# Will this change to a Trainium2 kernel pass its check?

The kernel runs 3 model parts in a row (whispe, codegen350, persimmon) on the 8 cores of one Trainium2 chip. It is written with Tile and Bass and kept as a source tree under src/, which a build step joins into one file. The check builds it, runs it in the instruction-level simulator with the race detector on, and compares the outputs with a reference. The source before the change passes.

## The change

~~~diff
--- a/src/codegen350/attend.py
+++ b/src/codegen350/attend.py
@@ -1,12 +1,11 @@
 from src.codegen350.config import TOKENS
 from src.common.attention import Attention
 from src.common.types import ALU
-BANKS = {"s": (4, 5), "st": (4, 5), "av": 6, "row": 6}
 def prepare(k):
     for x in "qkv":
         k.take(f"c.{x}")
     k.live["c.p"] = None
-    k.live["c.att"] = Attention(k, "c", TOKENS, True, BANKS)
+    k.live["c.att"] = Attention(k, "c", TOKENS, True)
     k["c.att"].prepare()
 def maxima(k, c, fill):
     a = k["c.att"]
--- a/src/codegen350/down.py
+++ b/src/codegen350/down.py
@@ -1,8 +1,9 @@
+from src.common.banks import PLAN
 from src.common.finish import send_partial
-def run(k, j, bank):
+def run(k, j):
     part = k.take(f"c.part{j}")
     hid, mix, at = k[f"c.hid{j // 2}"], k[f"c.mix{j // 2}"], j % 2
     pairs = [(mix, k["c.wo"])] + [(hid[:, m, :], k["c.wdn"][:, m, :]) for m in range(4)]
-    k.pipeline.run("c_down", [mix, k["c.wo"], hid, k["c.wdn"]], [(bank, pairs, at, part)])
+    k.pipeline.run("c_down", [mix, k["c.wo"], hid, k["c.wdn"]], [(PLAN["c.down"][j], pairs, at, part)])
     send_partial(k, k["e.got"][:, 1024 * j : 1024 * (j + 1)], part[:])
 
--- a/src/codegen350/rotary.py
+++ b/src/codegen350/rotary.py
@@ -1,4 +1,5 @@
 from src.codegen350.config import ROTARY, TILES
+from src.common.banks import PLAN
 from src.common.types import ALU, PARTS
 def load(k):
     angle = k.take("c.angle")
@@ -13,7 +14,7 @@
                 at = slice(head + odd, head + 2 * ROTARY, 2)
                 nc.gpsimd.tensor_copy(out=wide[:, i, :, at], in_=angle[:, i])
     for i, x in enumerate(("cos", "sin")):
-        ps = k.banks.bf16("c_angle", 6 + i, [PARTS, TILES, PARTS])
+        ps = k.banks.bf16("c_angle", PLAN["w.angle"] + i, [PARTS, TILES, PARTS])
         for j in range(TILES):
             nc.tensor.transpose(ps[:, j, :], wide[:, i, j, :], k.consts.ident[:])
         nc.vector.tensor_copy(out=k.take(f"c.{x}")[:], in_=ps[:].rearrange("p a b -> p (a b)"))
--- a/src/common/attention.py
+++ b/src/common/attention.py
@@ -1,10 +1,11 @@
+from src.common.banks import PLAN
 from src.common.types import ACT, ALU, AXIS, BF16, F32, PARTS
 HEAD = 64
 SCALE = 0.125
 CHUNK = 256
 class Attention:
-    def __init__(self, k, tag, tokens, causal, banks):
-        self.k, self.tag, self.tokens, self.causal, self.banks = k, tag, tokens, causal, dict(banks)
+    def __init__(self, k, tag, tokens, causal):
+        self.k, self.tag, self.tokens, self.causal, self.banks = k, tag, tokens, causal, PLAN[f"{tag}.attend"]
         self.q, self.kk, self.v, self.p = (k[f"{tag}.{x}"] for x in "qkvp")
         self.wide = 2 if tokens > 512 else 1
         self.turns = {"s": 0, "st": 0}
--- a/src/common/banks.py
+++ b/src/common/banks.py
@@ -1,6 +1,17 @@
 from src.common.types import BF16, F32, PARTS
 BANK = 2048
 WIDE = 512
+PLAN = {
+    "w.turn": (4, 5, 6, 7), "w.k": 0, "w.q": 2, "w.v": (6, 7),
+    "w.attend": {"s": (0, 2), "st": (4, 5), "av": 6, "row": 7},
+    "w.angle": 6, "w.warm": 5, "p.row": 6,
+    "w.out": (2, 0), "w.turn2": (4, 2),
+    "w.up": (2, 2), "w.down": (2, 4, 0, 2), "w.total": (0, 0), "w.down_trail": (2, 4),
+    "c.turn": 2, "c.project": 3, "c.swap": 3, "c.values": 5, "p.column": 5,
+    "c.up": (0, 2), "c.attend": {"s": (4, 5), "st": (4, 5), "av": 6, "row": 6},
+    "c.down": (4, 2, 0, 2), "c.total": (0, 6),
+    "p.turn": 4, "p.up": 0, "p.down": (4, 6, 0, 2), "p.total": (4, 6),
+}
 class Banks:
     def __init__(self, pool):
         self.pool = pool
--- a/src/common/finish.py
+++ b/src/common/finish.py
@@ -6,14 +6,15 @@
 def send_partial(k, got, part, after=None):
     k.exchange.scatter(got, part, "R (S t) c -> S (R t) c", after)
 def reduce_rows(k, pair, parts, rows, bias, residuals, at=0):
-    nc, sel = k.nc, k.consts.select
-    for n, ps in enumerate(pair):
-        wide, out = slice(512 * n, 512 * (n + 1)), ps[rows, 0, :]
+    nc, sel, last = k.nc, k.consts.select, len(parts) - 1
+    halves = [(slice(512 * n, 512 * (n + 1)), ps[rows, 0, :]) for n, ps in enumerate(pair)]
+    for wide, out in halves:
         add_row(k, out, bias, slice(at + wide.start, at + wide.stop), start=True, stop=False)
         for one in residuals:
             nc.tensor.matmul(out, lhsT=k.consts.ident[:, rows], rhs=one[:, wide], start=False, stop=False)
-        for i, (j, got) in enumerate(parts):
-            nc.tensor.matmul(out, lhsT=sel[:, j, rows], rhs=got[:, wide], start=False, stop=i == len(parts) - 1)
+    for i, (j, got) in enumerate(parts):
+        for wide, out in halves:
+            nc.tensor.matmul(out, lhsT=sel[:, j, rows], rhs=got[:, wide], start=False, stop=i == last)
 def collect(k, box, rows):
     k.exchange.gather(box[:, :, :], rows, "R p c -> S R p c")
 def copy_rows(k, out, pair, rows):
--- a/src/common/kit.py
+++ b/src/common/kit.py
@@ -11,6 +11,7 @@
     stream: object = None
     exchange: object = None
     pipeline: object = None
+    fold: object = None
     consts: object = None
     live: dict = field(default_factory=dict)
     def take(self, name):
--- a/src/persimmon/down.py
+++ b/src/persimmon/down.py
@@ -1,16 +1,15 @@
+from src.common.banks import PLAN
 from src.common.finish import send_partial
 from src.persimmon.config import FIRST_COLUMN, TILES
-BANKS = (4, 6, 0, 2)
 TURNS = [(j, half) for half in range(2) for j in range(TILES)]
-def run(k, turns):
+def run(k):
     jobs = []
-    for turn in turns:
-        j, half = TURNS[turn]
+    for turn, (j, half) in enumerate(TURNS):
         cols = slice(1024 * half, 1024 * (half + 1))
         pairs = [(k[f"p.hid{m // 4}"][:, m % 4, :], k[f"p.wdn{m // 2}"][:, m % 2, cols]) for m in range(8)]
-        jobs.append((BANKS[turn], pairs, j, k.take(f"p.part{turn}")))
+        jobs.append((PLAN["p.down"][turn], pairs, j, k.take(f"p.part{turn}")))
     k.pipeline.run("p_down", [k["p.hid0"], k["p.hid1"], *(k[f"p.wdn{i}"] for i in range(4))], jobs)
-    for turn in turns:
+    for turn in range(len(TURNS)):
         at = FIRST_COLUMN + 1024 * turn
         send_partial(k, k["e.got"][:, at : at + 1024], k[f"p.part{turn}"][:])
 
--- a/src/persimmon/ffn_up.py
+++ b/src/persimmon/ffn_up.py
@@ -1,3 +1,4 @@
+from src.common.banks import PLAN
 from src.common.landing import hidden
 from src.common.params import tall_columns
 from src.common.types import ACT, ALU, PARTS, SLICE
@@ -9,7 +10,7 @@
     nc, z, split = k.nc, hidden(k, "e.h1", 32), "p (s j t) -> p s j t"
     relu, hid = k.take("p.relu"), [k.take(f"p.hid{i}") for i in range(2)]
     for first in range(0, 8, 4):
-        ps = [k.banks.f32("p_up", first // 2 + i) for i in range(2)]
+        ps = [k.banks.f32("p_up", PLAN["p.up"] + first // 2 + i) for i in range(2)]
         at = [ps[i // 2][:, 0, 256 * (i % 2) : 256 * (i % 2 + 1)] for i in range(4)]
         for kb in range(8):
             for i in range(4):
--- a/src/persimmon/finish.py
+++ b/src/persimmon/finish.py
@@ -1,3 +1,4 @@
+from src.common.banks import PLAN
 from src.common.finish import collect, copy_rows, reduce_rows, store
 from src.common.landing import partial
 from src.common.params import row
@@ -6,7 +7,7 @@
     row(k, "p.bdn", k.ins["persimmon_b_down"], group)
 def run(k, half):
     y = k.live.get("p.y") or k.take("p.y")
-    cols, pair = slice(1024 * half, 1024 * (half + 1)), k.banks.pair("p_sum", 4 + 2 * half)
+    cols, pair = slice(1024 * half, 1024 * (half + 1)), k.banks.pair("p_sum", PLAN["p.total"][half])
     parts = [(FIRST + i, partial(k, "e.got", FIRST_COLUMN + 1024 * (TILES * half + i), 1024)) for i in range(TILES)]
     reduce_rows(k, pair, parts, ROWS, "p.bdn", (k["c.y"],), cols.start)
     copy_rows(k, y[:, cols], pair, ROWS)
--- a/src/persimmon/fold.py
+++ b/src/persimmon/fold.py
@@ -30,7 +30,10 @@
             )
         k.live["p.bias"] = k.small.tile([PARTS, BLOCKS], F32, name="p_bias", bufs=1)
         nc.vector.tensor_tensor(out=k["p.bias"][:], in0=ps[:, 0, :BLOCKS], in1=k["p.bup"][:], op=ALU.add)
-def weights(k, fb):
+def weights(k, blocks):
+    for fb in blocks:
+        _weights(k, fb)
+def _weights(k, fb):
     one, two, part = block(k, 0, fb), block(k, 1, fb), k["p.scaled"]
     gains = [k["p.gm32"][:, half, fb : fb + 1] for half in range(HALVES)]
     k.nc.scalar.activation(out=part[:, fb % 2, :], in_=two, func=ACT.Copy, scale=gains[1])
--- a/src/schedule.py
+++ b/src/schedule.py
@@ -8,6 +8,7 @@
 from src.codegen350 import qkv as c_qkv
 from src.codegen350 import rotary as c_rotary
 from src.common import landing
+from src.common.banks import PLAN
 from src.common.norms import EXP_SET
 from src.common.transpose import warm
 from src.persimmon import down as p_down
@@ -50,9 +51,6 @@
     w_attend.prepare(k)
     k.take_rows("w.xl", w.MINE)
     k.consts.late()
-def fold_weights(k, blocks):
-    for fb in blocks:
-        p_fold.weights(k, fb)
 def nothing():
     pass
 def run(k):
@@ -66,89 +64,94 @@
     c_rotary.tables(k)
     p_norm.widen(k)
     w_out.prepare(k)
-    fold = p_fold.Fold(k, 6)
-    warm(k, 5, 3)
-    fold.step(4)
-    w_out.project(k, w.LEAD, 2)
+    k.fold = p_fold.Fold(k, PLAN["p.row"])
+    warm(k, PLAN["w.warm"], 3)
+    k.fold.step(4)
+    first_feed_forward(k)
+    second_layer(k)
+    third_layer(k)
+def first_feed_forward(k):
+    fold, (out_lead, out_trail), (turn_lead, turn_trail) = k.fold, PLAN["w.out"], PLAN["w.turn2"]
+    w_out.project(k, w.LEAD, out_lead)
     fold.step(10)
     w_out.measure(k, w.LEAD)
-    w_out.send(k, w.LEAD, 4, "e.h0", "w.hl0")
+    w_out.send(k, w.LEAD, turn_lead, "e.h0", "w.hl0")
     w_out.keep(k, w.LEAD)
-    w_out.project(k, w.TRAIL, 0)
+    w_out.project(k, w.TRAIL, out_trail)
     fold.step(10)
     w_out.measure(k, w.TRAIL)
-    lead = w_up.start(k, w.LEAD, "e.h0", 2, 2)
+    lead, trail = (w_up.start(k, *x) for x in ((w.LEAD, "e.h0", PLAN["w.up"][0], 2), (w.TRAIL, "e.h1", PLAN["w.up"][1], 4)))
     lead.step(16)
     lead.store()
     lead.step(8)
-    w_out.send(k, w.TRAIL, 2, "e.h1", "w.hl1", shared=False)
+    w_out.send(k, w.TRAIL, turn_trail, "e.h1", "w.hl1", shared=False)
     lead.run()
+    k.stream.run_behind(p_plan.DOWN_LOADS[:2], k["w.arrived0"])
+    w_down.run(k, LEAD, PLAN["w.down"])
     w_out.keep(k, w.TRAIL)
-    k.take("p.scaled")
-    k.stream.run_behind(p_plan.DOWN_LOADS[:2], k["w.arrived0"])
-    w_down.run(k, LEAD, (0, 2, 4, 0))
     for j in LEAD:
         w_down.send(k, j)
-    trail = w_up.start(k, w.TRAIL, "e.h1", 2, 4)
     trail.step(32)
-    fold_weights(k, range(2, 6))
+    k.take("p.scaled")
+    p_fold.weights(k, range(2, 6))
     trail.store()
     k.nc.scalar.preload_act_table_set(EXP_SET)
     k.take_rows("w.y", w.MINE)
-    w_hand.total(k, w.LEAD, LEAD, 0)
+    w_hand.total(k, w.LEAD, LEAD, PLAN["w.total"][0])
     c_norm.norm(k)
-    w_down.run(k, TRAIL, (2, 4))
-    c_norm.send(k, 2)
-    fold_weights(k, (6, 7, 0))
+    w_down.run(k, TRAIL, PLAN["w.down_trail"])
+    c_norm.send(k, PLAN["c.turn"])
+def second_layer(k):
+    fold = k.fold
+    p_fold.weights(k, (6, 7, 0))
     w_hand.store(k, w.LEAD)
     c_attend.prepare(k)
     k.take_rows("c.y", c.MINE.stop)
     fold.step(8)
-    fold.turn(5)
-    warm(k, 5, 2)
-    c_qkv.project(k, 3)
+    fold.turn(PLAN["p.column"])
+    warm(k, PLAN["w.warm"], 2)
+    c_qkv.project(k, PLAN["c.project"])
     k.stream.run_behind(p_plan.DOWN_LOADS[2:], k["c.arrived"])
     for j in TRAIL:
         w_down.send(k, j, k["c.arrived"])
     w_hand.to_rank0(k, w.LEAD)
     w_hand.to_output(k, w.LEAD, LEAD)
-    lead, trail = c_up.start(k, c.LEAD, 0), c_up.start(k, c.TRAIL, 2)
+    lead, trail = (c_up.start(k, rows, bank) for rows, bank in zip((c.LEAD, c.TRAIL), PLAN["c.up"]))
     lead.step(4)
-    c_qkv.turns(k, 3, lambda: lead.step(10))
-    c_qkv.values(k, 5)
+    c_qkv.turns(k, PLAN["c.swap"], lambda: lead.step(10))
+    c_qkv.values(k, PLAN["c.values"])
     c_attend.maxima(k, 1, lambda: lead.step(4))
-    lead.step(32)
-    c_attend.weights(k, 1, lambda: trail.step(6))
+    c_attend.weights(k, 1, lambda: trail.step(3))
     c_attend.values(k, 1)
     trail.step(32)
     lead.store()
     trail.store()
     k.nc.scalar.preload_act_table_set(EXP_SET)
     c_attend.maxima(k, 0, nothing)
-    c_down.run(k, 2, 0)
+    c_down.run(k, 2)
     c_attend.weights(k, 0, nothing)
-    c_down.run(k, 3, 2)
+    c_down.run(k, 3)
     c_attend.values(k, 0)
-    w_hand.total(k, w.TRAIL, TRAIL, 0)
+    w_hand.total(k, w.TRAIL, TRAIL, PLAN["w.total"][1])
     w_hand.store(k, w.TRAIL)
-    c_down.run(k, 0, 4)
-    fold_weights(k, (1,))
+    c_down.run(k, 0)
+    p_fold.weights(k, (1,))
     w_hand.to_rank0(k, w.TRAIL)
-    c_hand.total(k, c.LEAD, C_LEAD, 0)
+    c_hand.total(k, c.LEAD, C_LEAD, PLAN["c.total"][0])
+def third_layer(k):
     p_norm.norm(k)
-    c_down.run(k, 1, 2)
-    p_norm.send(k, 4)
+    c_down.run(k, 1)
+    p_norm.send(k, PLAN["p.turn"])
     c_hand.store(k, c.LEAD)
     c_hand.to_rank0(k, c.LEAD)
     p_up.run(k)
-    c_hand.total(k, c.TRAIL, C_TRAIL, 6)
+    c_hand.total(k, c.TRAIL, C_TRAIL, PLAN["c.total"][1])
     c_hand.store(k, c.TRAIL)
     c_hand.to_rank0(k, c.TRAIL)
     w_hand.to_output(k, w.TRAIL, TRAIL, k["p.arrived"])
     c_hand.to_output(k, c.LEAD, C_LEAD, k["p.arrived"])
     c_hand.to_output(k, c.TRAIL, C_TRAIL)
-    p_down.run(k, range(3))
-    p_finish.run(k, 0)
-    p_down.run(k, range(3, 4))
-    p_finish.run(k, 1)
+    p_down.run(k)
+    for half in range(2):
+        p_finish.run(k, half)
 
--- a/src/whispe/attend.py
+++ b/src/whispe/attend.py
@@ -1,14 +1,14 @@
 from src.common.attention import Attention
+from src.common.banks import PLAN
 from src.common.landing import mixed
 from src.common.types import ALU
 from src.whispe import qkv
 from src.whispe.config import LEAD, TOKENS, TRAIL
-BANKS = {"s": (0, 2), "st": (4, 5), "av": 6, "row": 7}
 def prepare(k):
     for x in "qkv":
         k.take(f"w.{x}")
     k.take("w.p")
-    k.live["w.att"] = Attention(k, "w", TOKENS, False, BANKS)
+    k.live["w.att"] = Attention(k, "w", TOKENS, False)
     k["w.att"].prepare()
 def owners(k, c):
     lead = c < 2
@@ -44,7 +44,7 @@
         elif kind == "s":
             a.scores(2 * c + n // 2, n % 2)
         elif kind == "v":
-            qkv.values(k, n, 7 if n == 1 else 6)
+            qkv.values(k, n, PLAN["w.v"][n == 1])
         elif kind == "m":
             a.max_row(c)
         elif kind == "f":
--- a/src/whispe/norm_in.py
+++ b/src/whispe/norm_in.py
@@ -1,3 +1,4 @@
+from src.common.banks import PLAN
 from src.common.norms import CHUNK, gain_bias, inverse_deviation, moments_act, moments_dve, shift_scale
 from src.common.params import columns
 from src.common.transpose import BLOCKS, turn, warm
@@ -25,7 +26,7 @@
         shift_scale(k, x, x, mv, rstd, i, ALL)
 def turn_block(k, half, fb, engine):
     x, h, cols = k["w.x"], k["w.h"], slice(half * HALF, (half + 1) * HALF)
-    ps = k.banks.f32("w_turn", 4 + fb % 4)
+    ps = k.banks.f32("w_turn", PLAN["w.turn"][fb % 4])
     for i in range(3):
         turn(k, ps[:, 0, i * PARTS : (i + 1) * PARTS], x[:, 3 * half + i, :], ALL, fb)
     gain_bias(k, h[:, fb, cols], ps[:, 0, :HALF], k["w.ga"][:, fb : fb + 1], k["w.ba"][:, fb : fb + 1], engine)
@@ -40,7 +41,7 @@
 def run(k, then):
     k.take("w.h")
     k.take("w.junk")
-    warm(k, 0, 34)
+    warm(k, PLAN["w.k"], 34)
     first, mv0 = measure(k, 0)
     apply(k, first, mv0, inverse_deviation(k, mv0, ALL))
     second, mv1 = measure(k, 1)
--- a/src/whispe/qkv.py
+++ b/src/whispe/qkv.py
@@ -1,3 +1,4 @@
+from src.common.banks import PLAN
 from src.common.params import add_row, row, tall_columns
 from src.common.types import ACT, ALU, PARTS
 HALF = 384
@@ -10,9 +11,9 @@
         self.k, self.ps = k, {}
     def step(self, half, kb):
         k, cols = self.k, slice(half * HALF, (half + 1) * HALF)
-        for i, x in enumerate("kq"):
+        for x in "kq":
             if kb == 0:
-                self.ps[x] = k.banks.f32(f"w_{x}", half + 2 * i)
+                self.ps[x] = k.banks.f32(f"w_{x}", PLAN[f"w.{x}"] + half)
             ps = self.ps[x][:, 0, :HALF]
             k.nc.tensor.matmul(ps, lhsT=k[f"w.w{x}"][:, kb, :], rhs=k["w.h"][:, kb, cols], start=kb == 0, stop=kb == 7)
             if kb == 7:
~~~

## Review

The diff moves PSUM bank numbers into PLAN in src/common/banks.py and reorders calls in src/schedule.py. How does the Banks class place a tile from a bank number, and what makes a later tile on the same bank wait for an earlier one?

~~~text
$ cat -n src/common/banks.py | sed -n '1,60p'
1	from src.common.types import BF16, F32, PARTS
2	BANK = 2048
3	WIDE = 512
4	class Banks:
5	    def __init__(self, pool):
6	        self.pool = pool
7	    def f32(self, name, bank, count=1, parts=PARTS):
8	        assert 0 <= bank and bank + count <= 8
9	        return self.pool.tile([parts, count, WIDE], F32, offset=bank * BANK, name=name)
10	    def pair(self, name, bank):
11	        return [self.f32(f"{name}{n}", bank + n) for n in range(2)]
12	    def bf16(self, name, bank, shape):
13	        return self.pool.tile(list(shape), BF16, offset=bank * BANK, name=name)
~~~

Lines 7 to 13 place each tile at bank times 2048 bytes in one pool; those lines do not show what makes a later tile wait. The diff reorders src/schedule.py, so what is the old order of calls there?

~~~text
$ cat -n src/schedule.py | sed -n '24,103p'
24	from src.whispe import norm_in as w_norm
25	from src.whispe import out_proj as w_out
26	from src.whispe import plan as w_plan
27	from src.whispe import qkv as w_qkv
28	STAGES = (
29	    "start", "w.norm", "w.qkv", "w.attend", "w.out", "w.up", "w.down", "w.hand", "c.norm", "w.late", "c.qkv", 
30	    "c.attend", "c.up", "c.down", "w.last", "c.hand", "p.norm", "c.late", "p.up", "p.down", "p.finish", "end",
31	)
32	LEAD, TRAIL = range(4), range(4, 6)
33	C_LEAD, C_TRAIL = range(2, 4), range(2)
34	def shards():
35	    return {**w_plan.SHARDS, **c_plan.SHARDS, **p_plan.SHARDS}
36	def buffers(tables):
37	    weights = [*w_plan.WEIGHTS, *c_plan.WEIGHTS, *p_plan.WEIGHTS]
38	    return [*tables, *landing.BUFFERS, *weights, *w_plan.WORK, *c_plan.WORK, *p_plan.WORK]
39	def load(k):
40	    group = []
41	    w_norm.load(k)
42	    for one in (w_qkv.load, w_out.load, w_hand.load, c_norm.load, c_hand.load, p_finish.load):
43	        one(k, group)
44	    k.nc.scalar.preload_act_table_set(EXP_SET)
45	    k.stream.run(w_plan.LOADS[:3])
46	    k.stream.small(k.nc.sync, group)
47	    k.stream.run(w_plan.LOADS[3:] + c_plan.LOADS)
48	    for one in (w_up.load, c_up.load, p_up.load):
49	        one(k)
50	    w_attend.prepare(k)
51	    k.take_rows("w.xl", w.MINE)
52	    k.consts.late()
53	def fold_weights(k, blocks):
54	    for fb in blocks:
55	        p_fold.weights(k, fb)
56	def nothing():
57	    pass
58	def run(k):
59	    w_norm.run(k, w_qkv.Projections(k).step)
60	    k.stream.run(p_plan.UP_LOADS)
61	    k.local_rows(k["w.xl"], k.ins["whispe_x"], w.TILES)
62	    c_rotary.load(k)
63	    p_norm.load(k)
64	    w_attend.run(k)
65	    k.consts.selectors()
66	    c_rotary.tables(k)
67	    p_norm.widen(k)
68	    w_out.prepare(k)
69	    fold = p_fold.Fold(k, 6)
70	    warm(k, 5, 3)
71	    fold.step(4)
72	    w_out.project(k, w.LEAD, 2)
73	    fold.step(10)
74	    w_out.measure(k, w.LEAD)
75	    w_out.send(k, w.LEAD, 4, "e.h0", "w.hl0")
76	    w_out.keep(k, w.LEAD)
77	    w_out.project(k, w.TRAIL, 0)
78	    fold.step(10)
79	    w_out.measure(k, w.TRAIL)
80	    lead = w_up.start(k, w.LEAD, "e.h0", 2, 2)
81	    lead.step(16)
82	    lead.store()
83	    lead.step(8)
84	    w_out.send(k, w.TRAIL, 2, "e.h1", "w.hl1", shared=False)
85	    lead.run()
86	    w_out.keep(k, w.TRAIL)
87	    k.take("p.scaled")
88	    k.stream.run_behind(p_plan.DOWN_LOADS[:2], k["w.arrived0"])
89	    w_down.run(k, LEAD, (0, 2, 4, 0))
90	    for j in LEAD:
91	        w_down.send(k, j)
92	    trail = w_up.start(k, w.TRAIL, "e.h1", 2, 4)
93	    trail.step(32)
94	    fold_weights(k, range(2, 6))
95	    trail.store()
96	    k.nc.scalar.preload_act_table_set(EXP_SET)
97	    k.take_rows("w.y", w.MINE)
98	    w_hand.total(k, w.LEAD, LEAD, 0)
99	    c_norm.norm(k)
100	    w_down.run(k, TRAIL, (2, 4))
101	    c_norm.send(k, 2)
102	    fold_weights(k, (6, 7, 0))
103	    w_hand.store(k, w.LEAD)
~~~

Which callers across src/ take banks or pipelines, and at which lines?

~~~text
$ grep -rnE 'banks\.|pipeline|class |def (start|step|store|run|send|keep|measure|project)' src
src/main.py:10:from src.common.pipeline import Pipeline
src/main.py:28:        k.stream, k.pipeline = Stream(k), Pipeline(k)
src/schedule.py:58:def run(k):
src/common/transpose.py:8:        ps = k.banks.f32(name, bank + half)
src/common/transpose.py:16:    ps = k.banks.f32("warm", bank)
src/common/kit.py:3:class Kit:
src/common/kit.py:13:    pipeline: object = None
src/common/arena.py:6:class Buffer:
src/common/arena.py:35:class Arena:
src/common/banks.py:4:class Banks:
src/common/stream.py:5:class Load:
src/common/stream.py:9:class Stream:
src/common/stream.py:13:    def run_behind(self, loads, earlier):
src/common/stream.py:18:    def run(self, loads):
src/common/consts.py:5:class Consts:
src/common/finish.py:6:def send_partial(k, got, part, after=None):
src/common/finish.py:22:def store(k, box, out, first, tiles, after=None, last=False):
src/common/attention.py:5:class Attention:
src/common/attention.py:23:        ps = k.banks.f32(f"{self.tag}_s", self._next("s"), self.wide)
src/common/attention.py:35:        ps = k.banks.f32(f"{self.tag}_row", self.banks["row"])
src/common/attention.py:44:        ps = k.banks.f32(f"{self.tag}_st", self._next("st"))
src/common/attention.py:63:        ps = k.banks.f32(f"{self.tag}_av", self.banks["av"])
src/common/ffn.py:7:class Up:
src/common/ffn.py:17:            ps = [k.banks.f32(f"{self.name}{i}", self.bank + first // per + i) for i in range(group // per)]
src/common/ffn.py:30:    def step(self, count):
src/common/ffn.py:33:    def store(self):
src/common/ffn.py:38:    def run(self):
src/common/exchange.py:3:class Exchange:
src/common/pipeline.py:3:class Pipeline:
src/common/pipeline.py:8:    def run(self, name, operands, jobs):
src/common/pipeline.py:15:                pair = pairs_at.get(bank) or k.banks.pair(name, bank)
src/common/norms.py:28:class RowNorm:
src/whispe/ffn_down.py:2:def run(k, tiles, banks):
src/whispe/ffn_down.py:4:    k.pipeline.run("w_down", [k["w.hid"], k["w.wdn"]], [(bank, pairs, j, k.take(f"w.part{j}")) for bank, j in zip(banks, tiles)])
src/whispe/ffn_down.py:5:def send(k, j, after=None):
src/whispe/ffn_up.py:8:def start(k, rows, landing, bank, group):
src/whispe/norm_in.py:15:def measure(k, half):
src/whispe/norm_in.py:28:    ps = k.banks.f32("w_turn", 4 + fb % 4)
src/whispe/norm_in.py:40:def run(k, then):
src/whispe/hand_over.py:8:    k.live[f"w.total{rows.start}"] = pair = k.banks.pair("w_sum", bank)
(77 lines in all)
~~~

Old schedule line 86 calls w_out.keep for the trail rows before w_down.run at line 89; the diff puts keep behind w_down.run, whose third bank is now 0, the bank of the trail projection. The grep printed 40 of its 77 lines, so it listed only part of the callers of banks. What tiles does keep read in src/whispe/out_proj.py?

~~~text
$ cat -n src/whispe/out_proj.py | sed -n '1,60p'
1	from src.common.landing import hidden, mixed
2	from src.common.norms import RowNorm
3	from src.common.params import add_row, columns, row
4	from src.common.transpose import BLOCKS, turn_rows
5	from src.common.types import ALU
6	from src.whispe.config import MINE
7	def load(k, group):
8	    row(k, "w.bo", k.ins["whispe_b_o"], group)
9	    columns(k, "w.gm", k.ins["whispe_g_m"], BLOCKS, group)
10	    columns(k, "w.bm", k.ins["whispe_b_m"], BLOCKS, group)
11	def prepare(k):
12	    k.take("w.z")
13	    for name in ("w.hi", "w.lo"):
14	        k.take_rows(name, MINE)
15	def project(k, rows, bank):
16	    nc, wo, mixg = k.nc, k["w.wo"], mixed(k, rows.start, rows.stop)
17	    k.live[f"w.sum{rows.start}"] = pair = k.banks.pair("w_out", bank)
18	    for half, ps in enumerate(pair):
19	        cols, out = slice(512 * half, 512 * (half + 1)), ps[rows, 0, :]
20	        add_row(k, out, "w.bo", cols, start=True, stop=False)
21	        nc.tensor.matmul(out, lhsT=k.consts.ident[:, rows], rhs=k["w.xl"][:, cols], start=False, stop=False)
22	        for r in range(8):
23	            nc.tensor.matmul(out, lhsT=mixg[:, r, :], rhs=wo[:, r, cols], start=False, stop=r == 7)
24	def measure(k, rows):
25	    k.live[f"w.norm{rows.start}"] = RowNorm(k, k[f"w.sum{rows.start}"], rows)
26	def send(k, rows, bank, landing, hl, shared=True):
27	    k[f"w.norm{rows.start}"].write(k["w.z"], shared)
28	    own, to = k.take(hl), hidden(k, landing, rows.stop - rows.start)
29	    turn_rows(k, "w_turn2", bank, own, k["w.z"], rows, lambda half: k.exchange.gather_blocks(to, own[:], half))
30	def keep(k, rows):
31	    for half, ps in enumerate(k[f"w.sum{rows.start}"]):
32	        cols, x = slice(512 * half, 512 * (half + 1)), ps[rows, 0, :]
33	        k.nc.scalar.copy(out=k["w.hi"][rows, cols], in_=x)
34	        k.nc.vector.tensor_tensor(out=k["w.lo"][rows, cols], in0=x, in1=k["w.hi"][rows, cols], op=ALU.subtract)
~~~

Both orders come from the diff and old lines 77 to 89 of src/schedule.py. In src/common/pipeline.py, named by the grep, when does run allocate each bank pair, and does one pair serve two jobs that name the same bank?

~~~text
$ cat -n src/common/pipeline.py | sed -n '1,40p'
1	from src.common.types import PARTS
2	RING = 3
3	class Pipeline:
4	    def __init__(self, kit):
5	        self.kit, self.count = kit, 0
6	        names = ("full", "dve", "act")
7	        self.sets = [[kit.tc.alloc_semaphore(f"pipe{i}_{x}") for x in names] for i in range(RING)]
8	    def run(self, name, operands, jobs):
9	        k, nc = self.kit, self.kit.nc
10	        full, dve, act = self.sets[self.count % RING]
11	        self.count += 1
12	        done, pairs_at, last_use = {(full, 2 * len(jobs)): operands}, {}, {}
13	        with k.tc.tile_critical(name=name, done=done):
14	            for turn, (bank, pairs, j, out) in enumerate(jobs):
15	                pair = pairs_at.get(bank) or k.banks.pair(name, bank)
16	                pairs_at[bank] = pair
17	                done[(dve, turn + 1)], done[(act, turn + 1)] = [pair[0], out], [pair[1], out]
18	                for n, ps in enumerate(pair):
19	                    if bank in last_use:
20	                        nc.tensor.wait_ge((dve, act)[n], last_use[bank])
21	                    self.fill(ps[:, 0, :], pairs, j, n).then_inc(full, 1)
22	                nc.vector.wait_ge(full, 2 * turn + 1)
23	                nc.vector.tensor_copy(out=out[:, :512], in_=pair[0][:, 0, :]).then_inc(dve, 1)
24	                nc.scalar.wait_ge(full, 2 * turn + 2)
25	                nc.scalar.copy(out=out[:, 512:], in_=pair[1][:, 0, :]).then_inc(act, 1)
26	                last_use[bank] = turn + 1
27	    def fill(self, ps, pairs, j, n):
28	        for i, (left, right) in enumerate(pairs):
29	            mm = self.kit.nc.tensor.matmul(
30	                ps, lhsT=left[:, PARTS * j : PARTS * (j + 1)], rhs=right[:, 512 * n : 512 * (n + 1)],
31	                start=i == 0, stop=i == len(pairs) - 1,
32	            )
33	        return mm
~~~

The diff creates the trail Up object before lead.step instead of after w_down.send. In src/common/ffn.py, class Up, does start itself allocate tiles, claim PSUM or issue instructions, or does only step do so?

~~~text
$ cat -n src/common/ffn.py | sed -n '1,50p'
1	from src.common.types import ALU, PARTS, SLICE
2	def scale_block(k, h, kb, gain, bias):
3	    at = h[:, :, kb, :]
4	    return k.nc.vector.tensor_scalar(
5	        out=at, in0=at, scalar1=gain[:, kb : kb + 1], scalar2=bias[:, kb : kb + 1], op0=ALU.mult, op1=ALU.add
6	    )
7	class Up:
8	    def __init__(self, k, name, h, w, hid, bank, group, emit, before=None):
9	        self.k, self.name, self.h, self.w, self.hid = k, name, h, w, hid
10	        self.bank, self.group, self.emit, self.before = bank, group, emit, before
11	        self.ready, self.products = [], self._products()
12	    def _products(self):
13	        k, h, n, group = self.k, self.h, 8 * self.h.shape[3], self.group
14	        per = 512 // n
15	        blocks = h.shape[2]
16	        for first in range(0, self.hid.shape[1], group):
17	            ps = [k.banks.f32(f"{self.name}{i}", self.bank + first // per + i) for i in range(group // per)]
18	            at = [ps[i // per][:, 0, n * (i % per) : n * (i % per + 1)] for i in range(group)]
19	            for kb in range(blocks):
20	                if self.before and first == 0:
21	                    self.before(kb)
22	                for i, m in enumerate(range(first, first + group)):
23	                    k.nc.tensor.matmul(
24	                        at[i], lhsT=self.w[:, kb, PARTS * m : PARTS * (m + 1)], rhs=h[:, :, kb, :],
25	                        start=kb == 0 and i % per == 0, stop=kb == blocks - 1, skip_group_check=per > 1,
26	                    )
27	                    if kb == blocks - 1 and i % per == per - 1:
28	                        self.ready += [(m - d, at[i - d]) for d in reversed(range(per))]
29	                    yield
30	    def step(self, count):
31	        for _ in range(count):
32	            next(self.products, None)
33	    def store(self):
34	        split = "p (s j t) -> p s j t"
35	        while self.ready:
36	            m, pre = self.ready.pop(0)
37	            self.emit(m, self.hid[:, m, :].rearrange("p (j s t) -> p s j t", s=8, t=SLICE), pre.rearrange(split, s=8, t=SLICE))
38	    def run(self):
39	        for _ in self.products:
40	            self.store()
41	        self.store()
~~~

keep reads the w.sum pair at out_proj.py lines 31 to 34, and Pipeline.run opens a new pair per bank at line 15. Creating an Up issues no matmul; its step, run and store do the work. The diff drops lead.step(32): which lines of codegen350 call the fill functions, and how often?

~~~text
$ grep -rnE 'fill\(|then\(|for |Up\(|before|def ' src/codegen350
src/codegen350/down.py:2:def run(k, j, bank):
src/codegen350/down.py:5:    pairs = [(mix, k["c.wo"])] + [(hid[:, m, :], k["c.wdn"][:, m, :]) for m in range(4)]
src/codegen350/ffn_up.py:6:def load(k):
src/codegen350/ffn_up.py:8:def start(k, rows, bank):
src/codegen350/ffn_up.py:9:    def emit(m, out, pre):
src/codegen350/ffn_up.py:12:    return Up(k, "c_up", hidden(k, "e.h0", 64)[:, :, :, rows], k["c.wup"], positions, bank, 4, emit)
src/codegen350/norm_in.py:6:def load(k, group):
src/codegen350/norm_in.py:9:def norm(k):
src/codegen350/norm_in.py:11:def send(k, bank):
src/codegen350/hand_over.py:5:def load(k, group):
src/codegen350/hand_over.py:7:def total(k, rows, tiles, bank):
src/codegen350/hand_over.py:9:    reduce_rows(k, pair, [(j, partial(k, "e.got", 1024 * j, 1024)) for j in tiles], rows, "c.bdn", (k["w.y"],))
src/codegen350/hand_over.py:10:def store(k, rows):
src/codegen350/hand_over.py:12:def to_rank0(k, rows):
src/codegen350/hand_over.py:14:def to_output(k, rows, tiles, after=None):
src/codegen350/plan.py:30:    *(Buffer(f"c.mix{i}", (128, 256), BF16, "c.attend", "c.late") for i in range(2)),
src/codegen350/plan.py:31:    *(Buffer(f"c.hid{i}", (128, 4, 256), BF16, "c.attend", "c.late") for i in range(2)),
src/codegen350/plan.py:32:    *(Buffer(f"c.part{j}", (128, 1024), BF16, "c.down", "c.late") for j in range(4)),
src/codegen350/attend.py:5:def prepare(k):
src/codegen350/attend.py:6:    for x in "qkv":
src/codegen350/attend.py:11:def maxima(k, c, fill):
src/codegen350/attend.py:15:    for i in (2 * c, 2 * c + 1):
src/codegen350/attend.py:16:        for h in range(2):
src/codegen350/attend.py:18:        fill()
src/codegen350/attend.py:20:    fill()
src/codegen350/attend.py:21:def weights(k, c, fill):
src/codegen350/attend.py:22:    for pair in range(c + 1):
src/codegen350/attend.py:23:        for h in range(2):
src/codegen350/attend.py:25:            fill()
src/codegen350/attend.py:26:def values(k, c):
src/codegen350/attend.py:27:    def emit(h, mixed, rec):
src/codegen350/rotary.py:3:def load(k):
src/codegen350/rotary.py:5:    for i, x in enumerate(("cos", "sin")):
src/codegen350/rotary.py:7:def tables(k):
src/codegen350/rotary.py:9:    for i, x in enumerate(("cos", "sin")):
src/codegen350/rotary.py:11:        for head in (0, 64):
src/codegen350/rotary.py:12:            for odd in range(2):
src/codegen350/rotary.py:15:    for i, x in enumerate(("cos", "sin")):
src/codegen350/rotary.py:17:        for j in range(TILES):
src/codegen350/rotary.py:20:def turn(k, raw, pair, out, bank):
(50 lines in all)
~~~

Under the changed order w_down.run takes bank 0 while the w_out pair of out_proj.py line 17 still has keep ahead. In lib/concourse, where does Tile treat a new tile placed over one that a later instruction still reads?

~~~text
$ grep -rnE 'overlap|already released|after release|released|use.after|stale' lib/concourse
(library or docs, not printed)
~~~

The grep in lib/concourse pointed at tile_scheduler.py lines 172 to 222, about waiters on slots, not the rule itself. What do the docs/ pages state on offsets, release, waiting for a slot and tile_critical order?

~~~text
$ grep -rnE 'release|deadlock|tile_critical|program order|offset=|reorder' docs
(library or docs, not printed)
~~~

The grep pointed at docs/trainium-docs/programming-models/02-tile.md lines 48 to 65: a tile placed by hand makes its first write wait for earlier overlapping tiles. How is a read of the old tile treated once the new one has been written, as keep would do with the trail pair of w_out?

~~~text
$ cat -n docs/trainium-docs/programming-models/02-tile.md | sed -n '46,66p'
(library or docs, not printed)
~~~

The same page has a section on critical sections, named in docs/SKILL.md line 168. Which lines of it state how a critical section is ordered as one unit and how tile slots taken inside it wait?

~~~text
$ grep -rnE '[Cc]ritical section|manual_schedule|traced order|cycle' docs/trainium-docs/programming-models/02-tile.md
(library or docs, not printed)
~~~

Page 02-tile.md, line 48, makes the first write wait for the last use of the earlier tile, and line 184 says a manual_schedule region keeps each listed engine, or every engine if none is listed, in written order; what a section waits for was not read. Does src/ use manual_schedule or another order-fixing call, and over which engines?

~~~text
$ grep -rnE 'manual_schedule|issue_after|priority|schedule\.run|schedule import|fill\(\)$|in \(?["'"'"']?qk|EngineType|\bn in range\(2\)|Up\(k|_weights|psum_pool' src
src/main.py:13:ORDERED = {mybir.EngineType.PE, mybir.EngineType.Activation, mybir.EngineType.DVE, mybir.EngineType.Pool}
src/main.py:26:    with tc.sbuf_pool(name="arena", bufs=1) as sbuf, tc.sbuf_pool(name="small", bufs=2) as small, tc.psum_pool(name="banks", bufs=1) as psum:
src/main.py:29:        with open_exchange(tc, landing.allocate(k), landing.SENDS) as handle, tc.manual_schedule(engines=ORDERED):
src/main.py:33:            schedule.run(k)
src/schedule.py:53:def fold_weights(k, blocks):
src/schedule.py:94:    fold_weights(k, range(2, 6))
src/schedule.py:102:    fold_weights(k, (6, 7, 0))
src/schedule.py:135:    fold_weights(k, (1,))
src/common/banks.py:11:        return [self.f32(f"{name}{n}", bank + n) for n in range(2)]
src/common/attention.py:8:        self.q, self.kk, self.v, self.p = (k[f"{tag}.{x}"] for x in "qkvp")
src/common/attention.py:45:        for n in range(2):
src/whispe/ffn_up.py:17:    return Up(k, "w_up", h, k["w.wup"], positions, bank, group, emit, before)
src/whispe/attend.py:8:    for x in "qkv":
src/codegen350/ffn_up.py:12:    return Up(k, "c_up", hidden(k, "e.h0", 64)[:, :, :, rows], k["c.wup"], positions, bank, 4, emit)
src/codegen350/attend.py:6:    for x in "qkv":
src/codegen350/attend.py:18:        fill()
src/codegen350/attend.py:20:    fill()
src/codegen350/attend.py:25:            fill()
~~~

The grep showed src/main.py line 29 opening tc.manual_schedule over ORDERED, PE, Activation, DVE and Pool, and schedule.run at line 33 inside it. So keep cannot be moved ahead of the w_down section on ACT or DVE. Whether the section itself waits, or its first matmul on bank 0, was not read. Does the check end in a cycle?

## Verdict

1. The change moves bank numbers into PLAN and moves w_out.keep for TRAIL from before w_down.run(LEAD) to behind it. The section's banks go from (0, 2, 4, 0) to (2, 4, 0, 2).
2. The trail projection still writes the pair at banks 0 and 1 (out_proj.py lines 15 to 23). keep reads that pair on scalar and vector (lines 30 to 34). Before, keep stood ahead of the section that reuses bank 0.
3. Now job 2 of w_down takes bank 0 (pipeline.py line 15). Its first write must wait for the last use of the w_out pair (02-tile.md line 48), and that use is keep.
4. src/main.py lines 13 and 29 fix the written order on PE, Activation, DVE and Pool. keep therefore stands behind the section's vector and scalar copies, which wait on full (pipeline.py lines 22 to 25). The copies of job 2 need its matmuls, and those need keep: a cycle. A wait at the section's entry would close the same cycle.
5. The later bank tuples for c.down and p.total keep their old numbers. reduce_rows interleaves two halves in separate banks. Creating the trail Up early runs no matmul (ffn.py lines 11 to 29), though w_up.start was not read.
6. Open and weighed lower: the dropped lead.step(32) needs two or more fills in c_qkv.turns; the place of p.scaled in the arena; the reuse of the semaphore sets; the joined names. The cycle weighs most.

Forecast: deadlock.

## The check

~~~text
tile_stack_whispe_codegen350_persimmon.py: 43 modules, 1353 lines
E   concourse.bass_interp.DeadlockException: Deadlock detected!
E   Tile w_down0_1021 (needed by I-2025, InstRemoteWaitInc from src/common/pipeline.py:13) is waiting for a slot of tag 'offset=0 bytes=2048 bufs=1 align_bytes=32' of pool 'banks' (bufs=1); all of that tag's slots are held by w_out0_875.
E   If the tiles on a line above must be live at the same time, raise bufs= for their tag or give some of them another tag.
E   If tiles on the same bytes must be live at the same time, give one of them other bytes, for example with offset= or a larger ring window.
Core 0 deadlocked waiting for tile slot w_down0_1021 (space=PSUM, bytes=262144, tag=Some("offset=0 bytes=2048 bufs=1 align_bytes=32_banks_101")) in I-2025
(cores stuck: [0]; every core's waits and its program are in check.log)
1 failed
~~~

## Finding the cause

Yes: the check ended in that cycle, with w_down0 waiting at pipeline.py line 13 for the slot at offset 0 that w_out0 holds; line 13 is where the section opens. Which lines of src/ now name the entries of PLAN, so that a bank pair free of unfinished readers can be found for w_down?

~~~text
$ grep -rnE 'PLAN|"(w|p|c)\.[a-z_0-9]+": ' src
src/schedule.py:11:from src.common.banks import PLAN
src/schedule.py:67:    k.fold = p_fold.Fold(k, PLAN["p.row"])
src/schedule.py:68:    warm(k, PLAN["w.warm"], 3)
src/schedule.py:74:    fold, (out_lead, out_trail), (turn_lead, turn_trail) = k.fold, PLAN["w.out"], PLAN["w.turn2"]
src/schedule.py:83:    lead, trail = (w_up.start(k, *x) for x in ((w.LEAD, "e.h0", PLAN["w.up"][0], 2), (w.TRAIL, "e.h1", PLAN["w.up"][1], 4)))
src/schedule.py:90:    w_down.run(k, LEAD, PLAN["w.down"])
src/schedule.py:100:    w_hand.total(k, w.LEAD, LEAD, PLAN["w.total"][0])
src/schedule.py:102:    w_down.run(k, TRAIL, PLAN["w.down_trail"])
src/schedule.py:103:    c_norm.send(k, PLAN["c.turn"])
src/schedule.py:111:    fold.turn(PLAN["p.column"])
src/schedule.py:112:    warm(k, PLAN["w.warm"], 2)
src/schedule.py:113:    c_qkv.project(k, PLAN["c.project"])
src/schedule.py:119:    lead, trail = (c_up.start(k, rows, bank) for rows, bank in zip((c.LEAD, c.TRAIL), PLAN["c.up"]))
src/schedule.py:121:    c_qkv.turns(k, PLAN["c.swap"], lambda: lead.step(10))
src/schedule.py:122:    c_qkv.values(k, PLAN["c.values"])
src/schedule.py:135:    w_hand.total(k, w.TRAIL, TRAIL, PLAN["w.total"][1])
src/schedule.py:140:    c_hand.total(k, c.LEAD, C_LEAD, PLAN["c.total"][0])
src/schedule.py:144:    p_norm.send(k, PLAN["p.turn"])
src/schedule.py:148:    c_hand.total(k, c.TRAIL, C_TRAIL, PLAN["c.total"][1])
src/common/params.py:3:    "p.bdn": (0, 0), "w.bo": (32, 0), "w.bdn": (32, 1024), "c.bdn": (64, 0), "w.bv": (64, 1024),
src/common/banks.py:4:PLAN = {
src/common/banks.py:5:    "w.turn": (4, 5, 6, 7), "w.k": 0, "w.q": 2, "w.v": (6, 7),
src/common/banks.py:6:    "w.attend": {"s": (0, 2), "st": (4, 5), "av": 6, "row": 7},
src/common/banks.py:7:    "w.angle": 6, "w.warm": 5, "p.row": 6,
src/common/banks.py:8:    "w.out": (2, 0), "w.turn2": (4, 2),
src/common/banks.py:9:    "w.up": (2, 2), "w.down": (2, 4, 0, 2), "w.total": (0, 0), "w.down_trail": (2, 4),
src/common/banks.py:10:    "c.turn": 2, "c.project": 3, "c.swap": 3, "c.values": 5, "p.column": 5,
src/common/banks.py:11:    "c.up": (0, 2), "c.attend": {"s": (4, 5), "st": (4, 5), "av": 6, "row": 6},
src/common/banks.py:12:    "c.down": (4, 2, 0, 2), "c.total": (0, 6),
src/common/banks.py:13:    "p.turn": 4, "p.up": 0, "p.down": (4, 6, 0, 2), "p.total": (4, 6),
src/common/attention.py:1:from src.common.banks import PLAN
src/common/attention.py:8:        self.k, self.tag, self.tokens, self.causal, self.banks = k, tag, tokens, causal, PLAN[f"{tag}.attend"]
src/whispe/norm_in.py:1:from src.common.banks import PLAN
src/whispe/norm_in.py:29:    ps = k.banks.f32("w_turn", PLAN["w.turn"][fb % 4])
src/whispe/norm_in.py:44:    warm(k, PLAN["w.k"], 34)
src/whispe/attend.py:2:from src.common.banks import PLAN
src/whispe/attend.py:47:            qkv.values(k, n, PLAN["w.v"][n == 1])
src/whispe/qkv.py:1:from src.common.banks import PLAN
src/whispe/qkv.py:16:                self.ps[x] = k.banks.f32(f"w_{x}", PLAN[f"w.{x}"] + half)
src/persimmon/down.py:1:from src.common.banks import PLAN
(49 lines in all)
~~~

PLAN and the order in src/schedule.py decide the cure. What does the changed schedule place between the first feed-forward's trail projection and the lead total, and which banks does each call use?

~~~text
$ cat -n src/schedule.py | sed -n '56,130p'
56	def run(k):
57	    w_norm.run(k, w_qkv.Projections(k).step)
58	    k.stream.run(p_plan.UP_LOADS)
59	    k.local_rows(k["w.xl"], k.ins["whispe_x"], w.TILES)
60	    c_rotary.load(k)
61	    p_norm.load(k)
62	    w_attend.run(k)
63	    k.consts.selectors()
64	    c_rotary.tables(k)
65	    p_norm.widen(k)
66	    w_out.prepare(k)
67	    k.fold = p_fold.Fold(k, PLAN["p.row"])
68	    warm(k, PLAN["w.warm"], 3)
69	    k.fold.step(4)
70	    first_feed_forward(k)
71	    second_layer(k)
72	    third_layer(k)
73	def first_feed_forward(k):
74	    fold, (out_lead, out_trail), (turn_lead, turn_trail) = k.fold, PLAN["w.out"], PLAN["w.turn2"]
75	    w_out.project(k, w.LEAD, out_lead)
76	    fold.step(10)
77	    w_out.measure(k, w.LEAD)
78	    w_out.send(k, w.LEAD, turn_lead, "e.h0", "w.hl0")
79	    w_out.keep(k, w.LEAD)
80	    w_out.project(k, w.TRAIL, out_trail)
81	    fold.step(10)
82	    w_out.measure(k, w.TRAIL)
83	    lead, trail = (w_up.start(k, *x) for x in ((w.LEAD, "e.h0", PLAN["w.up"][0], 2), (w.TRAIL, "e.h1", PLAN["w.up"][1], 4)))
84	    lead.step(16)
85	    lead.store()
86	    lead.step(8)
87	    w_out.send(k, w.TRAIL, turn_trail, "e.h1", "w.hl1", shared=False)
88	    lead.run()
89	    k.stream.run_behind(p_plan.DOWN_LOADS[:2], k["w.arrived0"])
90	    w_down.run(k, LEAD, PLAN["w.down"])
91	    w_out.keep(k, w.TRAIL)
92	    for j in LEAD:
93	        w_down.send(k, j)
94	    trail.step(32)
95	    k.take("p.scaled")
96	    p_fold.weights(k, range(2, 6))
97	    trail.store()
98	    k.nc.scalar.preload_act_table_set(EXP_SET)
99	    k.take_rows("w.y", w.MINE)
100	    w_hand.total(k, w.LEAD, LEAD, PLAN["w.total"][0])
101	    c_norm.norm(k)
102	    w_down.run(k, TRAIL, PLAN["w.down_trail"])
103	    c_norm.send(k, PLAN["c.turn"])
104	def second_layer(k):
105	    fold = k.fold
106	    p_fold.weights(k, (6, 7, 0))
107	    w_hand.store(k, w.LEAD)
108	    c_attend.prepare(k)
109	    k.take_rows("c.y", c.MINE.stop)
110	    fold.step(8)
111	    fold.turn(PLAN["p.column"])
112	    warm(k, PLAN["w.warm"], 2)
113	    c_qkv.project(k, PLAN["c.project"])
114	    k.stream.run_behind(p_plan.DOWN_LOADS[2:], k["c.arrived"])
115	    for j in TRAIL:
116	        w_down.send(k, j, k["c.arrived"])
117	    w_hand.to_rank0(k, w.LEAD)
118	    w_hand.to_output(k, w.LEAD, LEAD)
119	    lead, trail = (c_up.start(k, rows, bank) for rows, bank in zip((c.LEAD, c.TRAIL), PLAN["c.up"]))
120	    lead.step(4)
121	    c_qkv.turns(k, PLAN["c.swap"], lambda: lead.step(10))
122	    c_qkv.values(k, PLAN["c.values"])
123	    c_attend.maxima(k, 1, lambda: lead.step(4))
124	    c_attend.weights(k, 1, lambda: trail.step(3))
125	    c_attend.values(k, 1)
126	    trail.step(32)
127	    lead.store()
128	    trail.store()
129	    k.nc.scalar.preload_act_table_set(EXP_SET)
130	    c_attend.maxima(k, 0, nothing)
~~~

Before the run it was left open whether c_qkv.turns calls its fill often enough once lead.step(32) is gone, since 32 steps are needed for c.hid1. How often does src/codegen350/qkv.py call the fill?

~~~text
$ grep -rnE . src/codegen350/qkv.py
1:from src.codegen350.config import TILES
2:from src.codegen350.rotary import turn
3:from src.common.ffn import scale_block
4:from src.common.landing import hidden
5:from src.common.types import PARTS, SLICE
6:def project(k, bank):
7:    nc, h, raw = k.nc, hidden(k, "e.h0", 64), k.take("c.raw")
8:    k.take("c.turn")
9:    ps = [k.banks.f32(f"c_{x}", bank + i) for i, x in enumerate("qkv")]
10:    for kb in range(8):
11:        k.live["c.arrived"] = scale_block(k, h, kb, k["c.ga"], k["c.ba"])
12:        for i, x in enumerate("qkv"):
13:            nc.tensor.matmul(ps[i][:, 0, :], lhsT=k[f"c.w{x}"][:, kb, :], rhs=h[:, :, kb, :], start=kb == 0, stop=kb == 7)
14:    for i, x in enumerate("qkv"):
15:        own = raw[:, i, :].rearrange("p (j s t) -> p s j t", s=8, t=SLICE)
16:        got = ps[i][:, 0, :].rearrange("p (s j t) -> p s j t", s=8, t=SLICE)
17:        if x == "k":
18:            nc.vector.tensor_copy(out=own, in_=got)
19:        else:
20:            nc.scalar.copy(out=own, in_=got)
21:def turns(k, bank, between):
22:    raw, scratch = k["c.raw"], k["c.turn"]
23:    for i, x in enumerate("qk"):
24:        turn(k, raw[:, i, :], (scratch[:, 2 * i, :], scratch[:, 2 * i + 1, :]), k[f"c.{x}"], bank + i)
25:        between()
26:def values(k, bank):
27:    nc, vt, v = k.nc, k.banks.bf16("c_vt", bank, [PARTS, TILES, PARTS]), k["c.v"]
28:    for j in range(TILES):
29:        nc.tensor.transpose(vt[:, j, :], k["c.raw"][:, 2, PARTS * j : PARTS * (j + 1)], k.consts.ident[:])
30:    nc.scalar.copy(out=v[:, 0, :, :64], in_=vt[:, :, :64])
31:    nc.scalar.copy(out=v[:, 1, :, 64:], in_=vt[:, :, 64:])
~~~

The trail Up is now created before w_out.send for TRAIL fills e.h1. Does w_up.start in src/whispe/ffn_up.py trace anything at creation that would read e.h1 or take a buffer too early?

~~~text
$ cat -n src/whispe/ffn_up.py | sed -n '1,30p'
1	from src.common.ffn import Up, scale_block
2	from src.common.landing import hidden
3	from src.common.params import tall_columns
4	from src.common.types import ACT
5	from src.whispe.config import HIDDEN
6	def load(k):
7	    tall_columns(k, "w.bup", k.ins["whispe_b_up"], HIDDEN // 128)
8	def start(k, rows, landing, bank, group):
9	    if "w.hid" not in k.live:
10	        k.take("w.hid")
11	    h = hidden(k, landing, rows.stop - rows.start)
12	    def emit(m, out, pre):
13	        k.nc.scalar.activation(out=out, in_=pre, func=ACT.Gelu_apprx_tanh, bias=k["w.bup"][:, m : m + 1])
14	    def before(kb):
15	        k.live[f"w.arrived{rows.start}"] = scale_block(k, h, kb, k["w.gm"], k["w.bm"])
16	    positions = k["w.hid"][:, :, 8 * rows.start : 8 * rows.stop]
17	    return Up(k, "w_up", h, k["w.wup"], positions, bank, group, emit, before)
~~~

The diff moves the take of p.scaled behind w_down.run and trail.step. Which stages do the Buffer lines of src/whispe/plan.py give to the tiles of this stretch?

~~~text
$ grep -rnE 'Buffer\(' src/whispe/plan.py
10:    Buffer("w.wq", (128, 8, 128), BF16, "start", "w.qkv"),
11:    Buffer("w.wk", (128, 8, 128), BF16, "start", "w.qkv"),
12:    Buffer("w.wv", (128, 8, 128), BF16, "start", "w.attend"),
13:    Buffer("w.wo", (128, 8, 1024), BF16, "start", "w.out"),
14:    Buffer("w.wup", (128, 8, 512), BF16, "start", "w.late"),
15:    Buffer("w.wdn", (128, 4, 1024), BF16, "start", "w.late"),
18:    Buffer("w.x", (128, 6, 1024), BF16, "start", "w.norm"),
19:    Buffer("w.xl", (128, 1024), BF16, "start", "w.out"),
20:    Buffer("w.junk", (128, 1024), BF16, "start", "w.norm"),
21:    Buffer("w.h", (128, 8, 768), BF16, "w.norm", "w.attend"),
22:    Buffer("w.q", (128, 2, 768), BF16, "start", "w.attend"),
23:    Buffer("w.k", (128, 2, 768), BF16, "start", "w.attend"),
24:    Buffer("w.v", (128, 2, 6, 128), BF16, "start", "w.attend"),
25:    Buffer("w.p", (128, 2, 2, 6, 256), BF16, "w.attend", "w.attend"),
26:    Buffer("w.mix", (128, 768), BF16, "w.attend", "w.out"),
27:    Buffer("w.hi", (128, 1024), BF16, "w.out", "w.last"),
28:    Buffer("w.lo", (128, 1024), BF16, "w.out", "w.last"),
29:    Buffer("w.z", (96, 1024), BF16, "w.out", "w.out"),
30:    Buffer("w.hl0", (128, 8, 64), BF16, "w.out", "w.late"),
31:    Buffer("w.hl1", (128, 8, 32), BF16, "w.out", "w.late"),
32:    Buffer("w.hid", (128, 4, 768), BF16, "w.up", "w.late"),
33:    *(Buffer(f"w.part{j}", (128, 1024), BF16, "w.down", "w.late") for j in range(6)),
34:    Buffer("w.y", (128, 1024), BF16, "w.hand", "c.late"),
~~~

start in src/whispe/ffn_up.py lines 8 to 17 takes w.hid and traces no instruction. turns in src/codegen350/qkv.py calls its fill twice, so the lead steps are 4 + 2*10, and the 3 fills of maxima add 3*4: 36 against 32 needed. The place of p.scaled was not read. Does the kernel pass once w_down leaves banks 0 and 1 to w_out?

The message says that w_down0, needed at src/common/pipeline.py line 13, waits for offset 0 of pool banks, held by w_out0. src/schedule.py line 80 projects the trail rows into the pair at banks 0 and 1. Its last readers are the scalar and vector instructions of w_out.keep, traced at line 91. w_down.run, at line 90, names bank 0 in its third job, so the section waits for keep, while the manual schedule of src/main.py line 29 keeps keep behind the section on both engines. The change set this off by moving keep below w_down.run while its tuple still held bank 0. Tuple (2, 4, 2, 4) avoids the banks that keep reads, and last_use in pipeline.py lines 19 and 20 orders each reuse inside the section.

~~~diff
--- a/src/common/banks.py
+++ b/src/common/banks.py
@@ -6,7 +6,7 @@
     "w.attend": {"s": (0, 2), "st": (4, 5), "av": 6, "row": 7},
     "w.angle": 6, "w.warm": 5, "p.row": 6,
     "w.out": (2, 0), "w.turn2": (4, 2),
-    "w.up": (2, 2), "w.down": (2, 4, 0, 2), "w.total": (0, 0), "w.down_trail": (2, 4),
+    "w.up": (2, 2), "w.down": (2, 4, 2, 4), "w.total": (0, 0), "w.down_trail": (2, 4),
     "c.turn": 2, "c.project": 3, "c.swap": 3, "c.values": 5, "p.column": 5,
     "c.up": (0, 2), "c.attend": {"s": (4, 5), "st": (4, 5), "av": 6, "row": 6},
     "c.down": (4, 2, 0, 2), "c.total": (0, 6),
~~~

The scheduler should no longer report a wait of w_down for w_out0, since the section takes banks 2 to 5 and keep reads banks 0 and 1. The check likely passes with keep still behind the section; the arena place of p.scaled stays unread.

~~~text
tile_stack_whispe_codegen350_persimmon.py: 43 modules, 1353 lines
Relative error of output 0 in the simulator: 3.462e-03
Relative error of output 1 in the simulator: 4.902e-03
Relative error of output 2 in the simulator: 5.745e-03
1 passed
~~~

## Why

The changed src/schedule.py calls w_out.keep for the trail rows at line 91, behind w_down.run at line 90, whose third job names bank 0. The trail pair of w_out lies in banks 0 and 1, and keep reads it on scalar and vector. src/main.py line 29 holds both engines to written order, so keep stands behind a section that needs it first. At the build the scheduler stopped with w_down0, needed at src/common/pipeline.py line 13, waiting for the slot at offset 0 held by w_out0. Changing only the w_down tuple to (2, 4, 2, 4) made the check pass with keep still behind.

In these versions the lead w_down.run with bank 0 ahead of the trail keep failed, while the trail keep ahead of it, or that run on banks 2 to 5 ahead of the keep, held.

Read before the verdict: src/common/banks.py:1-60, src/schedule.py:24-103, src/whispe/out_proj.py:1-60, src/common/pipeline.py:1-40, src/common/ffn.py:1-50, docs/trainium-docs/programming-models/02-tile.md:46-66.
